# Will this change to a Trainium2 kernel pass its check?

The kernel runs 3 model parts in a row (gptneo, difft, gpt2xl) on the 8 cores of one Trainium2 chip. It is written with Tile and Bass and kept as a source tree under src/, which a build step joins into one file. The check builds it, runs it in the instruction-level simulator with the race detector on, and compares the outputs with a reference. The source before the change passes.

## The change

~~~diff
--- a/src/common/stream.py
+++ b/src/common/stream.py
@@ -7,7 +7,7 @@
         self.behind = None
     def gate(self, arrival):
         self.behind = arrival
-    def load(self, tile, pieces, queues=None):
+    def load(self, tile, pieces, queues=None, flying=None):
         tc, sem = self.ctx.tc, self.sems[self.next % RING]
         self.next += 1
         with tc.tile_critical(name=f"load_{self.next}", done={(sem, 16 * len(pieces)): [tile[:]]}):
@@ -15,6 +15,8 @@
                 self.ctx.nc.sync.wait_ge(*self.behind)
                 self.behind = None
             for n, (out, in_) in enumerate(pieces):
+                if flying and n >= flying:
+                    self.ctx.nc.sync.wait_ge(sem, 16 * (n + 1 - flying))
                 (queues[n % len(queues)] if queues else self.ctx.nc.sync).dma_start(out=out, in_=in_).then_inc(sem, 16)
 def _strips(cols, strip):
     width = cols.stop - cols.start
--- a/src/gpt2xl/load.py
+++ b/src/gpt2xl/load.py
@@ -28,13 +28,13 @@
     ctx.nc.sync.dma_start(out=mask[:], in_=table[ctx.mine(1, 1), :, :].rearrange("r p o -> p (r o)"))
 def _past(ctx, tile, name, b):
     src = ctx.ins[name][b : b + STAGE, ctx.mine(3, 4), :, :]
-    ctx.stream.load(tile, [(tile[:, :, h, :], src[:, h, :, :].rearrange("b s e -> s b e")) for h in range(4)])
+    ctx.stream.load(tile, [(tile[:, :, h, :], src[:, h, :, :].rearrange("b s e -> s b e")) for h in range(4)], flying=1)
 def raw_keys(ctx):
     ctx.x_raw = []
     for b in range(0, B, STAGE):
         raw = ctx.arena.piece("x.kv", b * 512, [128, 4, RUN * 64], BF16)
         src, n = ctx.ins["gpt2xl_k_past"][b : b + STAGE, ctx.mine(3, 4), :, :], PAST // RUN
-        ctx.stream.load(raw, [(raw[j * n : (j + 1) * n, :, :], src[j, :, :, :].rearrange("h (n r) e -> n h (r e)", r=RUN)) for j in range(STAGE)])
+        ctx.stream.load(raw, [(raw[j * n : (j + 1) * n, :, :], src[j, :, :, :].rearrange("h (n r) e -> n h (r e)", r=RUN)) for j in range(STAGE)], flying=3)
         ctx.x_raw.append(raw)
 def keys(ctx):
     kT = ctx.arena.new("x.kT", [128, 2, B, PITCH], BF16)
~~~

## Review

The diff adds a wait on the load's own semaphore inside Stream.load in src/common/stream.py. How does load pick its semaphore from the ring, what does RING hold, and what else in this file increments or waits on these semaphores?

~~~text
$ cat -n src/common/stream.py | sed -n '1,60p'
1	from src.common.types import size_of
2	RING = 16
3	STRIP, WIDE = 512, 2048
4	class Stream:
5	    def __init__(self, ctx):
6	        self.ctx, self.sems, self.next = ctx, [ctx.tc.alloc_semaphore(f"stream_{i}") for i in range(RING)], 0
7	        self.behind = None
8	    def gate(self, arrival):
9	        self.behind = arrival
10	    def load(self, tile, pieces, queues=None):
11	        tc, sem = self.ctx.tc, self.sems[self.next % RING]
12	        self.next += 1
13	        with tc.tile_critical(name=f"load_{self.next}", done={(sem, 16 * len(pieces)): [tile[:]]}):
14	            if self.behind:
15	                self.ctx.nc.sync.wait_ge(*self.behind)
16	                self.behind = None
17	            for n, (out, in_) in enumerate(pieces):
18	                (queues[n % len(queues)] if queues else self.ctx.nc.sync).dma_start(out=out, in_=in_).then_inc(sem, 16)
19	def _strips(cols, strip):
20	    width = cols.stop - cols.start
21	    n = next(n for n in range(-(-width // strip), width + 1) if width % n == 0)
22	    step = width // n
23	    return [(slice(cols.start + i * step, cols.start + (i + 1) * step), slice(i * step, (i + 1) * step)) for i in range(n)]
24	class Panels:
25	    def __init__(self, ctx, name, rows, cols, per, dtype, part=128):
26	        self.per, self.rows, self.part, self.cols = per, rows, part, cols
27	        blocks = -(-rows // part)
28	        at, self.tiles = 0, []
29	        for first in range(0, blocks, per):
30	            n = min(per, blocks - first)
31	            self.tiles.append(ctx.arena.piece(name, at, [part, n, cols], dtype))
32	            at += n * cols * size_of(dtype)
33	    def __call__(self, k):
34	        return self.tiles[k // self.per][0 : min(self.part, self.rows - k * self.part), k % self.per, :]
35	    def load(self, stream, sources, strip=STRIP):
36	        for _ in self.loads(stream, sources, strip):
37	            pass
38	    def loads(self, stream, sources, strip=STRIP):
39	        p = self.part
40	        for t, tile in enumerate(self.tiles):
41	            r0, pieces = t * self.per * p, []
42	            full = min(self.per, (self.rows - r0) // p)
43	            rest = min(self.rows, r0 + self.per * p) - r0 - full * p
44	            for cols, src in sources:
45	                for out, in_ in _strips(cols, strip):
46	                    if full:
47	                        pieces.append((tile[:, 0:full, out], src[r0 : r0 + full * p, in_].rearrange("(k p) e -> p k e", p=p)))
48	                    if rest:
49	                        pieces.append((tile[0:rest, full, out], src[r0 + full * p : r0 + full * p + rest, in_]))
50	            stream.load(tile, pieces)
51	            yield True
~~~

Lines 2, 6 and 11 show 16 semaphores reused in turn by load, and line 18 adds 16 per piece; no clear stands in this file. Following the diff's hunk in src/gpt2xl/load.py: how many pieces do raw_keys and _past pass?

~~~text
$ cat -n src/gpt2xl/load.py | sed -n '1,75p'
1	import numpy as np
2	from src.common.evac import evac
3	from src.common.stream import Panels
4	from src.common.types import BF16, F32
5	from src.common.vectors import Columns
6	from src.gpt2xl.config import B, D, HID, PAST, PITCH, QKV, RUN, STAGE
7	def weights1(ctx):
8	    ins, w = ctx.ins, {}
9	    ctx.xw = w
10	    w["qkv"] = Panels(ctx, "x.wqkv", D, 3 * QKV, 7, BF16)
11	    w["qkv"].load(ctx.stream, [(slice(j * QKV, (j + 1) * QKV), ins[f"gpt2xl_w_{n}"][:, ctx.mine(192, QKV)]) for j, n in enumerate(("q", "k", "v"))])
12	def weights2(ctx):
13	    w = ctx.xw
14	    w["up"] = Panels(ctx, "x.wup", D, HID, 7, BF16)
15	    w["up"].load(ctx.stream, [(slice(0, HID), ctx.ins["gpt2xl_w_up"])])
16	def weights3(ctx):
17	    w = ctx.xw
18	    w["dn"] = Panels(ctx, "x.wdn", HID, D, 4, BF16)
19	    w["dn"].load(ctx.stream, [(slice(0, D), ctx.ins["gpt2xl_w_down"])])
20	def small(ctx):
21	    ins = ctx.ins
22	    own = [(n, ins[f"gpt2xl_{n}"][ctx.mine(192, QKV)]) for n in ("b_q", "b_k", "b_v")]
23	    ctx.x = Columns(ctx, "x.cols", own + [(n, ins[f"gpt2xl_{n}"]) for n in ("g_a", "b_a", "b_o", "g_m", "b_m", "b_down", "b_up")], ctx.nc.sync)
24	    counts = np.ones((8, 128, 1), np.float32)
25	    counts[0:7, 64:128] = 0.0
26	    table = ctx.nc.inline_tensor(counts, name="head_counts")
27	    mask = ctx.arena.new("x.mask", [128, 1], F32)
28	    ctx.nc.sync.dma_start(out=mask[:], in_=table[ctx.mine(1, 1), :, :].rearrange("r p o -> p (r o)"))
29	def _past(ctx, tile, name, b):
30	    src = ctx.ins[name][b : b + STAGE, ctx.mine(3, 4), :, :]
31	    ctx.stream.load(tile, [(tile[:, :, h, :], src[:, h, :, :].rearrange("b s e -> s b e")) for h in range(4)])
32	def raw_keys(ctx):
33	    ctx.x_raw = []
34	    for b in range(0, B, STAGE):
35	        raw = ctx.arena.piece("x.kv", b * 512, [128, 4, RUN * 64], BF16)
36	        src, n = ctx.ins["gpt2xl_k_past"][b : b + STAGE, ctx.mine(3, 4), :, :], PAST // RUN
37	        ctx.stream.load(raw, [(raw[j * n : (j + 1) * n, :, :], src[j, :, :, :].rearrange("h (n r) e -> n h (r e)", r=RUN)) for j in range(STAGE)])
38	        ctx.x_raw.append(raw)
39	def keys(ctx):
40	    kT = ctx.arena.new("x.kT", [128, 2, B, PITCH], BF16)
41	    for n, raw in enumerate(ctx.x_raw):
42	        for pair in range(2):
43	            bank = ctx.tp().rearrange("p (r c) -> p r c", r=RUN)
44	            for half in range(2):
45	                for r in range(RUN):
46	                    ctx.nc.tensor.transpose(bank[64 * half : 64 * half + 64, r, :], raw[:, 2 * pair + half, r * 64 : (r + 1) * 64], ctx.arena["c.ident"][:], tile_position=(0, 64 * half))
47	            out = kT[:, pair, n * STAGE : (n + 1) * STAGE, 0:PAST].rearrange("p b (n r) -> p b n r", r=RUN)
48	            evac(ctx, out, bank.rearrange("p r (b n) -> p b n r", b=STAGE), on="act")
49	        yield True
50	def weights_o(ctx):
51	    w, ins = ctx.xw, ctx.ins
52	    w["o"] = Panels(ctx, "x.wo", QKV, D, 2, BF16)
53	    w["o"].load(ctx.stream, [(slice(0, D), ins["gpt2xl_w_o"][ctx.mine(192, QKV), :])])
54	def values(ctx):
55	    ctx.xv = []
56	    for b in range(0, B, STAGE):
57	        ctx.xv.append(ctx.arena.again("x.kv", b * 512, [128, STAGE, 4, 64], BF16))
58	        _past(ctx, ctx.xv[-1], "gpt2xl_v_past", b)
~~~

Line 13 of src/common/stream.py hands the semaphore to tile_critical with a done count of 16 times the number of pieces. Where in lib/concourse is tile_critical defined, and where is its done argument turned into waits or clears of the semaphore?

~~~text
$ grep -rnE 'tile_critical|\bdone\b' lib/concourse
(library or docs, not printed)
~~~

Lines 29 to 37 of load.py show 4 pieces in _past (changed to flying=1) and STAGE pieces in raw_keys (flying=3). The grep pointed to lib/concourse/tile_rust.pyi:849-854 for tile_critical and done. Hazard one: an absolute count on a semaphore used again every 16 loads. Does the body start with the semaphore at zero?

~~~text
$ cat -n lib/concourse/tile_rust.pyi | sed -n '845,915p'
(library or docs, not printed)
~~~

Those stub lines give only the signature of tile_critical and do not show the semaphore's starting value. Which lines of the docs say what done= does with the semaphore, whether its count is relative to a cleared or lasting value, and how a wait inside the body that several DMA increments could meet is judged?

~~~text
$ grep -rnE 'done=|\bdone\b.*(count|semaphore)|semaphore race|then_inc.*(DMA|dma)|(DMA|dma).*then_inc|in any order|wait_ge.*(DMA|dma)|cumulative' docs
(library or docs, not printed)
~~~

The grep pointed to docs/trainium-docs/programming-models/02-tile.md:140-160, where done= counts from the section's entry, and to 05-dma-engines.md:70 and 427 on the semaphore increments of a DMA. How is a wait inside such a section treated, and does it see the same base for its value?

~~~text
$ cat -n docs/trainium-docs/programming-models/02-tile.md | sed -n '116,176p'
(library or docs, not printed)
~~~

Lines 147 and 157 of that page show that Tile adds the entry count to a wait of the body, so the count base is closed. Hazard two remains: flying=3 waits for 16 while three DMAs may be open. How do the simulator's libraries judge a wait that different increments can meet?

~~~text
$ grep -rnE '[Ss]emaphore race|SemaphoreRace|sem_race|semaphore_race|different increments|ambiguous.*(wait|inc)|(wait|inc).*ambiguous|racy.*(sem|wait)|any of (the|these|several) (inc|update)' lib/concourse
(library or docs, not printed)
~~~

The grep pointed to lib/concourse/race_detector.pyi:42, where SemaphoreRace is a class of its own. The rule behind it was not shown. What do that stub's lines say about the conditions under which a wait on DMA increments counts as a race of semaphores?

~~~text
$ cat -n lib/concourse/race_detector.pyi | sed -n '1,80p'
(library or docs, not printed)
~~~

Those stub lines name SemaphoreRace as a kind of RaceCondition and give no rule. The wait of flying=3 exists in raw_keys just when STAGE is above 3. What is STAGE, and where are raw_keys and the stream's loads and gates called in src/?

~~~text
$ grep -rnE 'STAGE *[,=]|\bSTAGE\b.*=|raw_keys\(|raw_keys\b|stream\.gate|\.sems\b|Stream\(|stream\.load\(' src
src/gptneo/load.py:10:    ctx.stream.load(own, [(own[g * 16 : g * 16 + 16, :], x[g, ctx.mine(1, 1), :, :].rearrange("r i d -> (r i) d")) for g in range(5)], (ctx.nc.sync, ctx.nc.scalar))
src/schedule.py:17:    c.stream.gate(c.ex["g.h0.a"].exchange.got[1])
src/schedule.py:20:    c.stream.gate(c.ex["g.h0.b"].exchange.got[1])
src/schedule.py:35:    c.stream.gate(c.ex["g.h1.a"].exchange.got[1])
src/schedule.py:40:    c.stream.gate(c.ex["g.h1.b"].exchange.got[1])
src/schedule.py:45:    c.stream.gate(c.ex["d.h0.a"].exchange.got[0])
src/schedule.py:50:    x_load.raw_keys(c)
src/schedule.py:55:    c.stream.gate(c.ex["d.h0.b"].exchange.got[1])
src/schedule.py:70:    c.stream.gate(c.ex["d.h1.b"].exchange.got[1])
src/common/ctx.py:18:        self.stream, self.mesh = Stream(self), Mesh(self)
src/common/stream.py:6:        self.ctx, self.sems, self.next = ctx, [ctx.tc.alloc_semaphore(f"stream_{i}") for i in range(RING)], 0
src/common/stream.py:11:        tc, sem = self.ctx.tc, self.sems[self.next % RING]
src/common/stream.py:50:            stream.load(tile, pieces)
src/gpt2xl/config.py:6:STAGE, RUN = 8, 8
src/gpt2xl/attn.py:35:            nc.tensor.matmul(mix[:, 2 * b : 2 * b + 2], lhsT=ctx.xv[b // STAGE][:, b % STAGE, 2 * pair : 2 * pair + 2, :].rearrange("p h e -> p (h e)"),
src/gpt2xl/load.py:30:    src = ctx.ins[name][b : b + STAGE, ctx.mine(3, 4), :, :]
src/gpt2xl/load.py:31:    ctx.stream.load(tile, [(tile[:, :, h, :], src[:, h, :, :].rearrange("b s e -> s b e")) for h in range(4)])
src/gpt2xl/load.py:32:def raw_keys(ctx):
src/gpt2xl/load.py:36:        src, n = ctx.ins["gpt2xl_k_past"][b : b + STAGE, ctx.mine(3, 4), :, :], PAST // RUN
src/gpt2xl/load.py:37:        ctx.stream.load(raw, [(raw[j * n : (j + 1) * n, :, :], src[j, :, :, :].rearrange("h (n r) e -> n h (r e)", r=RUN)) for j in range(STAGE)])
src/gpt2xl/load.py:47:            out = kT[:, pair, n * STAGE : (n + 1) * STAGE, 0:PAST].rearrange("p b (n r) -> p b n r", r=RUN)
src/gpt2xl/load.py:48:            evac(ctx, out, bank.rearrange("p r (b n) -> p b n r", b=STAGE), on="act")
src/gpt2xl/load.py:57:        ctx.xv.append(ctx.arena.again("x.kv", b * 512, [128, STAGE, 4, 64], BF16))
~~~

STAGE is 8 (config.py:6), so each raw_keys load waits at n=3 to 7 for 16, 32, 48, 64 and 80, each with three DMAs issued beyond the last proven count. Gates stand at schedule.py:17 to 70. Which doc lines judge a partial count of several DMAs on one semaphore?

~~~text
$ grep -rnE 'in flight.*(semaphore|count)|(semaphore|count).*in flight|(one|same|shared?) semaphore|partial (count|sum)|race detector.*(sem|wait|DMA)|SemaphoreRace|mix(ed|es|ture)? .*increments|sum of' docs
(library or docs, not printed)
~~~

The grep pointed to docs/trainium-docs/engines/05-dma-engines.md:152, which takes up two DMAs in flight on one semaphore and an early pass of a wait. How does that passage end: does the detector report such a wait, and does it make an exception for DMAs of one queue?

~~~text
$ cat -n docs/trainium-docs/engines/05-dma-engines.md | sed -n '128,156p'
(library or docs, not printed)
~~~

Line 152 makes no exception for one queue, and neither it nor line 131 has a word on the detector: count 16 can be filled by early engines of later DMAs. raw_keys has three open at the first wait, _past just one. Which lib lines tell how the detector treats updates and waits of concurrent DMAs on one semaphore?

~~~text
$ grep -rnE '(wait|count|value|semaphore).*(could|can|may|might) be (met|satisfied|reached|filled)|(concurrent|unordered|outstanding|racing) (DMA|dma|update|increment)s?.*sem|sem.*(concurrent|unordered|outstanding|racing) (DMA|dma|update|increment)|race_detector.*(update|wait|sem)|(race|Race).*semaphore' lib/concourse
(library or docs, not printed)
~~~

The last lines name race_detector.py as the detector for semaphores but print no rule on concurrent DMA updates, so an exemption for one queue was not ruled out by code. The open question: does the partial wait of flying=3 in raw_keys get reported as a semaphore race?

## Verdict

1. The change makes nc.sync wait on a load's own semaphore before later pieces: flying=1 in _past, flying=3 in raw_keys.
2. Before, stream.py:10-18 issued every piece without such waits; the done count, 16 times the pieces, marked the tile as finished.
3. Count base: closed. By 02-tile.md:157 Tile adds the entry count of a listed semaphore to the body's own wait_ge, so reuse of the 16 semaphores (stream.py:2, 11) does not shift the value.
4. Deadlock: each wait at piece n asks for increments of pieces issued ahead of it in the same body (load.py:31, 37; both pass no queues, so nc.sync issues them). The gates of schedule.py stand ahead of the first piece as before. A block through other traffic on nc.sync was not traced and weighs little.
5. _past: piece n waits for 16n with n pieces issued, the full sum, so the wait has one meaning.
6. raw_keys: STAGE is 8 (config.py:6). At n=3 the wait is for 16 while three pieces have issued 48. 05-dma-engines.md:147-152 says engines add one each independently and a later DMA's increments can fill such a count. Waits for 32 to 80 follow likewise.
7. This risk weighs most. The detector's own rule was not read, so an exemption for one queue stays open; a semaphore race is likely.

Forecast: semaphore race.

## The check

~~~text
tile_stack_gptneo_difft_gpt2xl.py: 39 modules, 1443 lines
E   concourse.bass_interp.WorkerRaceCondition: Worker process crashed during simulation: 1 (exit code 1), 2 (exit code 1), 3 (exit code 1), 4 (exit code 1), 5 (exit code 1), 6 (exit code 1), 7 (exit code 1), 8 (exit code 1)
E   Worker 1 raised bass_rust.SemaphoreRace: SP (I-14678) waits for semaphore $108 stream_7 >= 32, which can be met by SP (I-3058) (incremented it to 32) and also by SP (I-3060) (incremented it to 64): on hardware the wait may pass after either.
E   (The other workers' errors are in this exception's `raised`, and on stderr.)
1 failed
~~~

## Finding the cause

The output answers the open question: the detector reports a SemaphoreRace at an SP wait for stream_7 >= 32, met by increments to 32 and to 64. Which source lines does check.log give for I-14678, I-3058 and I-3060, and do the other workers report the same wait?

~~~text
$ grep -rnE 'I-14678|I-3058|I-3059|I-3060|stream_7|SemaphoreRace|src/[a-z0-9_/]+\.py' check.log
29:bass_rust.SemaphoreRace: SP (I-14678) waits for semaphore $108 stream_7 >= 32, which can be met by SP (I-3058) (incremented it to 32) and also by SP (I-3060) (incremented it to 64): on hardware the wait may pass after either.
43:bass_rust.SemaphoreRace: SP (I-14678) waits for semaphore $108 stream_7 >= 32, which can be met by SP (I-3058) (incremented it to 32) and also by SP (I-3060) (incremented it to 64): on hardware the wait may pass after either.
57:bass_rust.SemaphoreRace: SP (I-14678) waits for semaphore $108 stream_7 >= 32, which can be met by SP (I-3058) (incremented it to 32) and also by SP (I-3060) (incremented it to 64): on hardware the wait may pass after either.
71:bass_rust.SemaphoreRace: SP (I-14678) waits for semaphore $108 stream_7 >= 32, which can be met by SP (I-3058) (incremented it to 32) and also by SP (I-3060) (incremented it to 64): on hardware the wait may pass after either.
85:bass_rust.SemaphoreRace: SP (I-14678) waits for semaphore $108 stream_7 >= 32, which can be met by SP (I-3058) (incremented it to 32) and also by SP (I-3060) (incremented it to 64): on hardware the wait may pass after either.
99:bass_rust.SemaphoreRace: SP (I-14678) waits for semaphore $108 stream_7 >= 32, which can be met by SP (I-3058) (incremented it to 32) and also by SP (I-3060) (incremented it to 64): on hardware the wait may pass after either.
113:bass_rust.SemaphoreRace: SP (I-14678) waits for semaphore $108 stream_7 >= 32, which can be met by SP (I-3058) (incremented it to 32) and also by SP (I-3060) (incremented it to 64): on hardware the wait may pass after either.
127:bass_rust.SemaphoreRace: SP (I-14678) waits for semaphore $108 stream_7 >= 32, which can be met by SP (I-3058) (incremented it to 32) and also by SP (I-3060) (incremented it to 64): on hardware the wait may pass after either.
142:E   Worker 1 raised bass_rust.SemaphoreRace: SP (I-14678) waits for semaphore $108 stream_7 >= 32, which can be met by SP (I-3058) (incremented it to 32) and also by SP (I-3060) (incremented it to 64): on hardware the wait may pass after either.
~~~

All eight workers report the same wait I-14678 on stream_7, and no source line stands in the matched lines. Does the text around the first report in check.log name the line that issued the wait or the increments, so that the load can be told from it?

~~~text
$ cat -n check.log | sed -n '1,44p'
1	INFO:   [tile-sched] seeded slot tags at schedule_block entry: 197
2	INFO: coresim phase load the stock activation tables: 6.71s wall, 5.62s cpu in this process
3	INFO: coresim shared blob: 0.12GiB/core x 8 cores = 0.96GiB (poisoned at alloc) less 0.54GiB of inputs used in place; top mems: gpt2xl_v_past=0.02GiB, gpt2xl_k_past=0.02GiB, gpt2xl_w_v=0.00GiB, gpt2xl_w_q=0.00GiB, gpt2xl_w_o=0.00GiB, gpt2xl_w_k=0.00GiB, gptneo_w_up=0.00GiB, gptneo_w_down=0.00GiB; the run needs 0.5GiB (extra 0.0GiB), 0.5GiB fits
4	INFO: coresim phase allocate and poison shared mems (131 mems): 4.53s wall, 34.63s cpu in this process
5	INFO: forking 8 workers as a tree
6	Worker: 1, cores: [0]
7	Worker: 2, cores: [1]
8	Worker: 3, cores: [2]
9	Worker: 4, cores: [3]
10	Worker: 5, cores: [4]
11	Worker: 6, cores: [5]
12	Worker: 7, cores: [6]
13	Worker: 8, cores: [7]
14	INFO: coresim phase fork 8 workers: 1.33s wall, 1.24s cpu in this process
15	INFO: coresim phase copy 0.1 GB of inputs into 8 cores (0.6 GB used in place): 0.40s wall, 0.30s cpu in this process
16	Worker 3 failed:
29	bass_rust.SemaphoreRace: SP (I-14678) waits for semaphore $108 stream_7 >= 32, which can be met by SP (I-3058) (incremented it to 32) and also by SP (I-3060) (incremented it to 64): on hardware the wait may pass after either.
30	Worker 2 failed:
43	bass_rust.SemaphoreRace: SP (I-14678) waits for semaphore $108 stream_7 >= 32, which can be met by SP (I-3058) (incremented it to 32) and also by SP (I-3060) (incremented it to 64): on hardware the wait may pass after either.
44	Worker 6 failed:
~~~

Those log lines name no source line for I-14678, so the load is identified from the source: three open pieces at a wait occur with flying=3. The open question for this run: does a wait for the full sum of the issued pieces, made once per group of flying, clear the report?

The message names an SP wait for stream_7 >= 32 that the increment to 32 by I-3058 and the increment to 64 by I-3060 can both meet. The two lines that the diff adds inside the piece loop of src/common/stream.py make such a wait. In raw_keys (src/gpt2xl/load.py:37, flying=3) at n=3 the body asks for 16 while pieces 0, 1 and 2 have been issued, which add 48. With an entry count of 16, which is likely here, that reads as >= 32, with steps to 32, 48 and 64. The DMA engines finish independently, so early engines of the later pieces can fill the count. With flying=1 the awaited value equals the full sum of the issued pieces. A full-sum wait after each group of flying pieces keeps at most that many open.

~~~diff
--- a/src/common/stream.py
+++ b/src/common/stream.py
@@ -15,8 +15,8 @@
                 self.ctx.nc.sync.wait_ge(*self.behind)
                 self.behind = None
             for n, (out, in_) in enumerate(pieces):
-                if flying and n >= flying:
-                    self.ctx.nc.sync.wait_ge(sem, 16 * (n + 1 - flying))
+                if flying and n and n % flying == 0:
+                    self.ctx.nc.sync.wait_ge(sem, 16 * n)
                 (queues[n % len(queues)] if queues else self.ctx.nc.sync).dma_start(out=out, in_=in_).then_inc(sem, 16)
 def _strips(cols, strip):
     width = cols.stop - cols.start
~~~

The check likely passes: raw_keys then waits for 48 and 96 relative to entry, each the full sum of the pieces issued, and the four-piece loads of _past keep their waits for 16, 32 and 48. The remaining risk is a stall on nc.sync elsewhere, which is unlikely.

~~~text
tile_stack_gptneo_difft_gpt2xl.py: 39 modules, 1443 lines
Relative error of output 0 in the simulator: 4.757e-03
Relative error of output 1 in the simulator: 6.747e-03
Relative error of output 2 in the simulator: 8.115e-03
1 passed
~~~

## Why

With flying=3, the changed load in src/common/stream.py made nc.sync wait on the load's own semaphore before the fourth piece of each raw_keys load (src/gpt2xl/load.py, eight pieces) for 16 above entry, while the three pieces issued by then add 48. All eight workers raised SemaphoreRace at an SP wait for stream_7 >= 32, which increments to 32 and to 64 could both meet. No printed line ties that wait to a source line; that it belongs to a raw_keys load entered at 16 is inferred. The repair changed only the waits: those of raw_keys became the full sums 48 and 96, those of _past (flying=1) stayed, and the check passed.

In these runs, waits between a load's pieces for part of the issued sum failed; no such waits, as before the change, and waits for the full issued sum held.

Read before the verdict: src/common/stream.py:1-60, src/gpt2xl/load.py:1-75, lib/concourse/tile_rust.pyi:845-915, docs/trainium-docs/programming-models/02-tile.md:116-176, lib/concourse/race_detector.pyi:1-80, docs/trainium-docs/engines/05-dma-engines.md:128-156.
